# Will this change to a Trainium2 kernel pass its check?

The kernel runs 3 model parts in a row (loftr, citri, dsdec) on the 8 cores of one Trainium2 chip. It is written with Tile and Bass and kept as a source tree under src/, which a build step joins into one file. The check builds it, runs it in the instruction-level simulator with the race detector on, and compares the outputs with a reference. The source before the change passes.

## The change

~~~diff
--- a/src/dsdec/load.py
+++ b/src/dsdec/load.py
@@ -13,9 +13,9 @@
 def early(k):
     return by_heads(k, "w_uk") + whole(k, "w_kv", "dsdec_w_kv") + halves(k, "w_qd", "dsdec_w_q")
 def middle(k):
-    return by_heads(k, "w_uv") + halves(k, "w_gate", "dsdec_w_gate") + whole(k, "w_od", "dsdec_w_o")
+    return by_heads(k, "w_uv") + halves(k, "w_gate", "dsdec_w_gate")
 def late(k):
-    return halves(k, "w_upd", "dsdec_w_up")
+    return whole(k, "w_od", "dsdec_w_o") + halves(k, "w_upd", "dsdec_w_up")
 def last(k):
     down, at, out = k.ins["dsdec_w_down"][:, :].rearrange("(r x) n -> x r n", r=8), 0, []
     for m, size in enumerate(PIECES):
--- a/src/dsdec/run.py
+++ b/src/dsdec/run.py
@@ -3,7 +3,7 @@
 from src.common.names import ACT
 from src.common.sync import Section
 from src.dsdec import absorb, cache, context, ffn, fresh, merge, project, scores
-PIECES = range(12, 15)
+PIECES = range(10, 15)
 LATS = " ".join(f"lat{b}" for b in range(6))
 def turn_cache(k, name, numbers, engines=("act", "dve")):
     with Section(k, name, **cache.touched(numbers, engines)) as s:
@@ -16,14 +16,14 @@
         absorb.fill(k, s, *names)
 def query(k):
     with Section(k, "dsdec_query",
-                 pe="ones land_hsum parts w_sq mean16 squeezed w_ex sqT ident hT1 w_qd0 w_qd1 w_kv qn ukT qnT qr lat5 "
+                 pe="ones land_hsum parts w_sq mean16 squeezed w_ex sqT ident hT1 w_qd0 w_qd1 w_kv qn ukT qnT qr lat4 "
                     "b0 b1 b2 b3 b4 b5 b6 b7",
                  act="vecs2 squeezed gate xdT sqT qnT msg_q latT b1 b2 b5 b6",
                  dve="parts mean vecs2 mean16 gate gls y48 x48 xdT hT1 small qn kvs turns qc qs qr msg_q b0 b1 b3 b4 b7",
                  pool="small half") as s:
         last, gate = pool.run(k, s)
         s.early(last, "w_down0 w_down1 w_down2 w_down3")
-        cache.piece(k, s, 11, "act", bank=2)
+        cache.piece(k, s, 9, "act", bank=2)
         warm.spin(k, 3, bank=5)
         absorb.run(k, s, *project.run(k, s, finish.kept(k, s, gate)))
 def wait_for_queries(k):
--- a/src/loftr/norm_in.py
+++ b/src/loftr/norm_in.py
@@ -24,8 +24,7 @@
         affine = turn.affine_act if c > 1 else turn.affine_dve
         marks.append(affine(k, s, out[:, c, :], views[c // 2][:, c % 2, :], of(k, gain, c), of(k, bias, c)))
     return marks[1], marks[3]
-def run(k, s, *vectors):
-    a, b = normed(k, s, k["xa"][:, :], k["xb"][0:SIDE, :], k["xna"][:, :], k["xnb"][0:SIDE, :])
+def first(k, s, a, b, *vectors):
     wait(k.nc.scalar, *vectors)
     return turned(k, s, k["xna"], k["xnb"], k["hT"], "loftr_g_a", "loftr_b_a", (0, 1), a, b)
 
--- a/src/loftr/run.py
+++ b/src/loftr/run.py
@@ -4,6 +4,7 @@
 from src.common.sync import Section
 from src.dsdec import cache
 from src.loftr import attn_out, handover, keys, mix, mlp, norm_in, query, state
+from src.loftr.config import SIDE
 def front(k):
     with Section(k, "loftr_front",
                  pe="ones vec_rows tap_rows xna xnb hT ident pick bias w_k w_v ka kb vxa vxb b0 b1 b2 b3 b4 b5 b6 b7",
@@ -12,12 +13,14 @@
                  pool="stat_a stat_b half") as s:
         warm.prime(k, s, ACT.Exp)
         warm.spin(k, 8, bank=6)
+        normed = norm_in.normed(k, s, k["xa"][:, :], k["xb"][0:SIDE, :], k["xna"][:, :], k["xnb"][0:SIDE, :])
         early = vectors.turn(k, s, vectors.FIRST, "vec_rows", "vecs", 7)
-        warm.spin(k, 6, bank=6)
+        warm.spin(k, 5, bank=6)
+        keys.biases(k)
+        warm.spin(k, 7, bank=6)
+        ready = norm_in.first(k, s, *normed, early)
+        warm.spin(k, 2, bank=6)
         s.early(vectors.turn(k, s, vectors.TAPS, "tap_rows", "taps", 7, early), "taps")
-        keys.biases(k)
-        warm.spin(k, 4, bank=6)
-        ready = norm_in.run(k, s, early)
         warm.spin(k, 2, bank=6)
         keys.run(k, s, ready)
 def queries(k):
@@ -25,7 +28,7 @@
         query.run(k, s)
 def middle(k):
     with Section(k, "loftr_middle",
-                 pe="land_state ident sx qT mixa mixb mixT xa xb pick bias x2na x2nb h2T hidT xT_lo xT_hi un lat4 lat5 ones vec_rows2 "
+                 pe="land_state ident sx qT mixa mixb mixT xa xb pick bias x2na x2nb h2T hidT xT_lo xT_hi un lat3 lat4 ones vec_rows2 "
                     "b0 b1 b2 b3 b4 b5 b6 b7",
                  act="primed half sx mixT x2a x2b vecs h2T hidT xT_hi edges cstat un hTc vecs2 latT b0 b1 b2 b3 b4 b5 b6 b7",
                  dve="sx inv mixa mixb mixT stats statsb stat_a stat_b x2na x2nb vecs h2T x2a x2b ident taps diag_a xT_lo edges "
@@ -37,11 +40,10 @@
         def piece(*numbers, bank=None):
             for i in numbers:
                 pieces.append(cache.piece(k, s, i, "act", pieces[-1] if pieces else (), bank))
-        mixed = mix.run(k, s, state_in, lambda *read: (attn_out.start(k, *state_in, *read), piece(8), warm.spin(k, 2, bank=6)))
-        h2, x2 = attn_out.run(k, s, mixed, lambda: (warm.spin(k, 3, bank=6), piece(9), warm.spin(k, 3, bank=6)))
+        mixed = mix.run(k, s, state_in, lambda *read: (attn_out.start(k, *state_in, *read), piece(6), warm.spin(k, 2, bank=6)))
+        h2, x2 = attn_out.run(k, s, mixed, lambda: (warm.spin(k, 3, bank=6), piece(7), warm.spin(k, 3, bank=6)))
         hidden = mlp.up(k, s, h2)
-        taps.by_dve(k, s, 0)
-        diag = taps.by_dve(k, s, 1)
+        diag = taps.by_dve(k, s, 0)
         mlp.biases(k, x2)
         vectors.turn(k, s, vectors.SECOND, "vec_rows2", "vecs2", 3, hidden[3])
         y = {("a", 0): mlp.down(k, s, "a", 0, hidden), ("b", 0): mlp.down(k, s, "b", 0), ("a", 1): mlp.down(k, s, "a", 1)}
@@ -58,7 +60,7 @@
         last = conv.convolve(k, s, 3)
         s.early(last, "diag_b")
         warm.spin(k, 3, bank=4)
-        piece(10, bank=5)
+        piece(8, bank=5)
         warm.spin(k, 3, bank=4)
         conv.turned(k, s, *conv.normed(k, s, first, last))
         for mark in (turned, y["b", 1]):
--- a/src/schedule.py
+++ b/src/schedule.py
@@ -50,14 +50,15 @@
     loftr.front(k)
     taps.by_pool(k, 2)
     gather(k, 0, k["land_state"][:, :, :], k["part"][:, :])
-    taps.by_pool(k, 3)
+    for c in (3, 1):
+        taps.by_pool(k, c)
     k.stream.pause("land_state")
     up, down = loftr_load.weights(k, "w_mup", "w_mdown")
     lat = dsdec_load.cache(k)
     k.stream.run("stream_loftr2", [up, down, *lat[5:]])
     k.stream.run("stream_citri", citri_load.weights(k))
     loftr.queries(k)
-    dsdec.turn_cache(k, "cache_a", range(0, 8))
+    dsdec.turn_cache(k, "cache_a", range(0, 6))
     loftr.middle(k)
     rows_from_first(k, 2, k["x48"][:, :, :].rearrange("p c t -> p (c t)"), k["x48s"][:, :, :].rearrange("p c t -> p (c t)"))
     rows_to_first(k, 4, [(lambda r: k.rows0[r], k["y0a"][:, :]), (lambda r: k.tail0[r], k["y0b"][0:32, :])], [k.rows0, k.tail0])
@@ -68,8 +69,9 @@
     gather(k, 1, k["land_hsum"][:, :], k["msg_hsum"][:, :], "R p f -> S (R p) f")
     dsdec.fill(k, "hT1", "sqT", "msg_q", "q32", "p32")
     rows_from_first(k, 3, k["y48"][:, :, :].rearrange("p c t -> p (c t)"), k["y48s"][:, :, :].rearrange("p c t -> p (c t)"), last=True)
+    k.stream.run("stream_gate", dsdec_load.middle(k))
     k.stream.pause("y48")
-    k.stream.run("stream_middle", dsdec_load.middle(k) + dsdec_load.late(k))
+    k.stream.run("stream_up", dsdec_load.late(k))
 def last_layer(k):
     dsdec.turn_uk(k)
     dsdec.query(k)
~~~

## Review

The diff splits norm_in.run into a call to norm_in.normed and a new first, and moves both in src/loftr/run.py. From the hunk in src/loftr/norm_in.py, which tiles, banks and waits do normed and turned use, and where did the wait on the vectors stand?

~~~text
$ cat -n src/loftr/norm_in.py | sed -n '1,40p'
1	from src.common import norms, turn
2	from src.common.sync import wait
3	from src.common.vectors import of
4	from src.loftr.config import EPS, ROWS, SIDE, TOKENS
5	def normed(k, s, xa, xb, outa, outb, ready_a=(), ready_b=()):
6	    root_a = norms.statistics(k, s, [xa], k["stats"], k["stat_a"][:, :], EPS, [ready_a])
7	    root_b = norms.statistics(k, s, [xb], k["statsb"][0:SIDE], k["stat_b"][0:SIDE, :], EPS, [ready_b])
8	    a = norms.centre(k, s, outa, xa, k["stat_a"], root_a)
9	    b = norms.centre(k, s, outb, xb, k["stat_b"][0:SIDE], root_b)
10	    return a, b
11	def turned(k, s, a, b, out, gain, bias, banks, ready_a, ready_b):
12	    nc, marks = k.nc, []
13	    views = [k.bank16(bank)[:, 0:2 * TOKENS].rearrange("p (c t) -> p c t", c=2) for bank in banks]
14	    wait(nc.tensor, ready_a)
15	    for c in range(4):
16	        nc.tensor.transpose(views[c // 2][:, c % 2, 0:ROWS], a[:, 128 * c:128 * c + 128], k["ident"][:, :])
17	    wait(nc.tensor, ready_b)
18	    for c in range(4):
19	        t = nc.tensor.transpose(views[c // 2][:, c % 2, ROWS:TOKENS], b[0:SIDE, 128 * c:128 * c + 128],
20	                                k["ident"][0:SIDE, 0:SIDE])
21	        if c % 2:
22	            wait(nc.scalar if c == 3 else nc.vector, s.pe(t))
23	    for c in range(4):
24	        affine = turn.affine_act if c > 1 else turn.affine_dve
25	        marks.append(affine(k, s, out[:, c, :], views[c // 2][:, c % 2, :], of(k, gain, c), of(k, bias, c)))
26	    return marks[1], marks[3]
27	def run(k, s, *vectors):
28	    a, b = normed(k, s, k["xa"][:, :], k["xb"][0:SIDE, :], k["xna"][:, :], k["xnb"][0:SIDE, :])
29	    wait(k.nc.scalar, *vectors)
30	    return turned(k, s, k["xna"], k["xnb"], k["hT"], "loftr_g_a", "loftr_b_a", (0, 1), a, b)
~~~

The lines show that normed itself takes no vectors, turned uses banks 0 and 1, and only nc.scalar waits on vectors at line 29 while affine_dve handles chunks 0 and 1. Following the import of of in line 3 of norm_in.py and vectors.turn in the diff, which engine writes vecs and taps, and which waits does the turn hold?

~~~text
$ cat -n src/common/vectors.py | sed -n '1,70p'
1	from src.common.arena import Slot
2	from src.common.names import BF16, F32
3	from src.common.sync import wait
4	EARLY = {"loftr_g_a": 4, "loftr_b_a": 4, "loftr_b_q": 4, "loftr_g_m": 4, "loftr_b_m": 4, "loftr_b_mup": 8}
5	LATE = {"citri_g_a0": 8, "citri_b_a0": 8, "citri_b_up0": 16, "citri_b_down0": 8, "citri_b_sq0": 1, "citri_b_ex0": 8,
6	        "citri_ls0": 8, "dsdec_g_a": 16, "dsdec_g_m": 16, "spare": 1}
7	ROWS = EARLY | LATE
8	FIRST, SECOND = sum(EARLY.values()), sum(LATE.values())
9	TAPS = 11 * 8
10	BIAS = [("loftr_b_k", 0), ("loftr_b_v", 0), ("loftr_b_o", 0), ("loftr_b_mdown", 0), ("citri_b_down0", 0),
11	        ("citri_b_down0", 512), ("citri_b_ex0", 0), ("citri_b_ex0", 512)]
12	def slots():
13	    c = "const"
14	    return [
15	        Slot("vec_rows", (128, 128), BF16, c, 2816, "load", "keys"),
16	        Slot("vec_rows2", (128, 128), BF16, c, 256, "load", "mlp"),
17	        Slot("tap_rows", (128, 128), BF16, c, 3072, "load", "taps"),
18	        Slot("vecs", (128, FIRST), F32, c, 3328, "load", "end"),
19	        Slot("vecs2", (128, SECOND), F32, c, 3456, "load", "end"),
20	        Slot("taps", (128, TAPS), F32, c, 3840, "load", "mlp"),
21	        Slot("bias", (4, 512), BF16, c, 4256, "load", "mlp"),
22	        Slot("bias2", (4, 512), BF16, c, 1536, "load", "own_gate"),
23	    ]
24	def of(k, name, i=0, count=1):
25	    at = i
26	    for n, rows in ROWS.items():
27	        if n == name:
28	            break
29	        at += rows
30	    tile, at = ("vecs", at) if name in EARLY else ("vecs2", at - FIRST)
31	    return k[tile][:, at:at + count]
32	def add_bias(k, out, name, i=0, rows=128, cols=slice(0, 512)):
33	    r = BIAS.index((name, 512 * i))
34	    return k.nc.tensor.matmul(out, k["pick"][:, r % 4, 0:rows], k[table(r)][:, cols], start=True, stop=False)
35	def table(r):
36	    return "bias" if r < 4 else "bias2"
37	def rows(k, slot, names):
38	    out, at = [], 0
39	    for name in names:
40	        source = k.ins["citri_b_sq0" if name == "spare" else name][:].rearrange("(r c) -> r c", c=128)
41	        out.append((slot, k[slot][at:at + ROWS[name], :], source))
42	        at += ROWS[name]
43	    return out
44	def bias_rows(k, which):
45	    return [(table(r), k[table(r)][r % 4:r % 4 + 1, :], k.ins[BIAS[r][0]][BIAS[r][1]:BIAS[r][1] + 512].rearrange("(r c) -> r c", r=1))
46	            for r in which]
47	def taps(k):
48	    return [("tap_rows", k["tap_rows"][0:TAPS, :], k.ins["citri_taps0"][:, :].rearrange("j (c e) -> (j c) e", e=128))]
49	def turn(k, s, rows, source, out, bank, *ready):
50	    nc, turned = k.nc, k.bank16(bank)
51	    wait(nc.tensor, *ready)
52	    wait(nc.vector, s.pe(nc.tensor.transpose(turned[:, 0:rows], k[source][0:rows, :], k["ident"][0:rows, 0:rows])))
53	    return s.dve(nc.vector.tensor_copy(k[out][:, :], turned[:, 0:rows]))
~~~

The lines of norm_in.py show that normed calls norms.statistics and norms.centre. The diff moves normed ahead of vectors.turn in src/loftr/run.py. Following line 1 of norm_in.py, on which engines do statistics and centre issue, what do they wait for, and do they read anything that vectors.turn prepares?

~~~text
$ cat -n src/common/norms.py | sed -n '1,50p'
1	from src.common.names import ALU
2	from src.common.sync import wait
3	def statistics(k, s, pieces, stats, out, eps, ready=()):
4	    v, rows = k.nc.vector, out.shape[0]
5	    for i, piece in enumerate(pieces):
6	        wait(v, *(ready[i] if ready else ()))
7	        m = s.dve(v.bn_stats(stats[:, 6 * i:6 * i + 6], piece))
8	    wait(v, m)
9	    m = s.dve(v.bn_aggr(out, stats[:, 0:6 * len(pieces)]))
10	    wait(v, m)
11	    m = s.dve(v.tensor_scalar(out[:, 1:2], out[:, 1:2], eps, None, ALU.add))
12	    return root(k, s, out[:, 1:2], out[:, 1:2], k["half"][0:rows, 0:1], m)
13	def root(k, s, out, x, half, *ready):
14	    wait(k.nc.gpsimd, *ready)
15	    return s.pool(k.nc.gpsimd.tensor_tensor(out, x, half, ALU.pow))
16	def centre(k, s, out, x, stat, *ready):
17	    wait(k.nc.vector, *ready)
18	    return s.dve(k.nc.vector.tensor_scalar(out, x, stat[:, 0:1], stat[:, 1:2], ALU.subtract, ALU.mult))
~~~

The DVE copies vecs and taps out of bank 7 and the TAPS turn's tensor wait takes early; statistics and centre run on DVE with the root on Pool, reading half but no vecs. From the hunk in src/loftr/run.py, what stands in front, queries and middle around the moved lines, and which banks and cache pieces are used there?

~~~text
$ cat -n src/loftr/run.py | sed -n '1,75p'
1	from src.citri import conv, taps
2	from src.common import vectors, warm
3	from src.common.names import ACT
4	from src.common.sync import Section
5	from src.dsdec import cache
6	from src.loftr import attn_out, handover, keys, mix, mlp, norm_in, query, state
7	def front(k):
8	    with Section(k, "loftr_front",
9	                 pe="ones vec_rows tap_rows xna xnb hT ident pick bias w_k w_v ka kb vxa vxb b0 b1 b2 b3 b4 b5 b6 b7",
10	                 act="primed half hT vecs kma kea kmb keb vxa part b1 b4",
11	                 dve="xa xb stats statsb stat_a stat_b xna xnb vecs hT kma kmb kea keb ka kb vxb part b0 b2 b3 b5 b7",
12	                 pool="stat_a stat_b half") as s:
13	        warm.prime(k, s, ACT.Exp)
14	        warm.spin(k, 8, bank=6)
15	        early = vectors.turn(k, s, vectors.FIRST, "vec_rows", "vecs", 7)
16	        warm.spin(k, 6, bank=6)
17	        s.early(vectors.turn(k, s, vectors.TAPS, "tap_rows", "taps", 7, early), "taps")
18	        keys.biases(k)
19	        warm.spin(k, 4, bank=6)
20	        ready = norm_in.run(k, s, early)
21	        warm.spin(k, 2, bank=6)
22	        keys.run(k, s, ready)
23	def queries(k):
24	    with Section(k, "loftr_query", pe="hT w_q b2 b3", act="qm qe", dve="vecs b_q1 qm qe qT b2 b3") as s:
25	        query.run(k, s)
26	def middle(k):
27	    with Section(k, "loftr_middle",
28	                 pe="land_state ident sx qT mixa mixb mixT xa xb pick bias x2na x2nb h2T hidT xT_lo xT_hi un lat4 lat5 ones vec_rows2 "
29	                    "b0 b1 b2 b3 b4 b5 b6 b7",
30	                 act="primed half sx mixT x2a x2b vecs h2T hidT xT_hi edges cstat un hTc vecs2 latT b0 b1 b2 b3 b4 b5 b6 b7",
31	                 dve="sx inv mixa mixb mixT stats statsb stat_a stat_b x2na x2nb vecs h2T x2a x2b ident taps diag_a xT_lo edges "
32	                     "cstats cstat un hTc vecs2 b0 b1 b2 b3 b4 b5 b6 b7",
33	                 pool="stat_a stat_b cstat half xT_lo xT_hi x48s") as s:
34	        state_in = state.run(k, s)
35	        warm.prime(k, s, ACT.Gelu_apprx_tanh)
36	        pieces = []
37	        def piece(*numbers, bank=None):
38	            for i in numbers:
39	                pieces.append(cache.piece(k, s, i, "act", pieces[-1] if pieces else (), bank))
40	        mixed = mix.run(k, s, state_in, lambda *read: (attn_out.start(k, *state_in, *read), piece(8), warm.spin(k, 2, bank=6)))
41	        h2, x2 = attn_out.run(k, s, mixed, lambda: (warm.spin(k, 3, bank=6), piece(9), warm.spin(k, 3, bank=6)))
42	        hidden = mlp.up(k, s, h2)
43	        taps.by_dve(k, s, 0)
44	        diag = taps.by_dve(k, s, 1)
45	        mlp.biases(k, x2)
46	        vectors.turn(k, s, vectors.SECOND, "vec_rows2", "vecs2", 3, hidden[3])
47	        y = {("a", 0): mlp.down(k, s, "a", 0, hidden), ("b", 0): mlp.down(k, s, "b", 0), ("a", 1): mlp.down(k, s, "a", 1)}
48	        _, low = handover.run(k, s, 0, y["a", 0], y["b", 0])
49	        y["b", 1] = mlp.down(k, s, "b", 1)
50	        s.early(("pe", s.count["pe"]), "w_o w_mup w_mdown")
51	        conv.convolve(k, s, 0, low, diag)
52	        turned, high = handover.run(k, s, 1, y["a", 1], y["b", 1])
53	        for half, ready in enumerate((low, high)):
54	            handover.kept(k, s, half, ready)
55	        first = conv.convolve(k, s, 1)
56	        s.early(first, "diag_a")
57	        conv.convolve(k, s, 2, high)
58	        last = conv.convolve(k, s, 3)
59	        s.early(last, "diag_b")
60	        warm.spin(k, 3, bank=4)
61	        piece(10, bank=5)
62	        warm.spin(k, 3, bank=4)
63	        conv.turned(k, s, *conv.normed(k, s, first, last))
64	        for mark in (turned, y["b", 1]):
65	            s.early(mark, "y0a y0b")
~~~

front and the functions it calls use s.early, s.dve and Section, and nothing printed shows what they do. Following the import from src.common.sync in src/dsdec/run.py and src/loftr/run.py, when does early release a tile, and which counts do marks and waits use?

~~~text
$ cat -n src/common/sync.py | sed -n '1,80p'
1	ENGINES = ("pe", "act", "dve", "pool")
2	def lines(tc):
3	    return {e: tc.alloc_semaphore(f"line_{e}") for e in ENGINES}
4	class Section:
5	    def __init__(self, k, name, **uses):
6	        self.k, self.uses, self.done = k, uses, {}
7	        self.count = dict.fromkeys(ENGINES, 0)
8	        self.guard = k.tc.tile_critical(name=name, done=self.done)
9	    def __enter__(self):
10	        self.guard.__enter__()
11	        return self
12	    def __exit__(self, *error):
13	        if error[0] is None:
14	            for e, names in self.uses.items():
15	                assert self.count[e], f"{e} has no mark"
16	                self.early((self.k.lines[e], self.count[e]), names)
17	            assert all(e in self.uses for e in ENGINES if self.count[e]), "an engine's tensors are not listed"
18	        return self.guard.__exit__(*error)
19	    def early(self, mark, names):
20	        mark = (self.k.lines.get(mark[0], mark[0]), mark[1]) if isinstance(mark[0], str) else mark
21	        self.done.setdefault(mark, []).extend(self.k[n][:] for n in names.split())
22	    def _mark(self, engine, inst):
23	        self.count[engine] += 1
24	        inst.then_inc(self.k.lines[engine], 1)
25	        return self.k.lines[engine], self.count[engine]
26	    def pe(self, inst):
27	        return self._mark("pe", inst)
28	    def act(self, inst):
29	        return self._mark("act", inst)
30	    def dve(self, inst):
31	        return self._mark("dve", inst)
32	    def pool(self, inst):
33	        return self._mark("pool", inst)
34	def wait(engine, *marks):
35	    for sem, count in marks:
36	        engine.wait_ge(sem, count)
~~~

The diff moves cache pieces to lower numbers, shrinks the range in cache_a, moves w_od to late, adds a by_pool tap and drops a by_dve one, all without a tile map shown. Which lines of src/ place or touch the lat tiles, the landing of w_od, latT, diag tiles, and the weights of dsdec_load?

~~~text
$ grep -rnE 'PIECES|"lat|lat\{|latT|w_od|w_gate|diag_|by_pool|by_dve|w_upd|stream\.(run|pause)|def biases' src
src/citri/plan.py:12:        Slot("diag_a", (128, 2, TAPS, 256), BF16, "wa", 0, "taps", "conv"),
src/citri/plan.py:13:        Slot("diag_b", (128, 2, TAPS, 256), BF16, "diag", 0, "taps", "conv"),
src/citri/taps.py:5:    return k["diag_a" if c < 2 else "diag_b"][:, c % 2]
src/citri/taps.py:6:def by_pool(k, c):
src/citri/taps.py:7:    with Section(k, f"citri_taps{c}", pool="ident taps " + ("diag_a" if c < 2 else "diag_b")) as s:
src/citri/taps.py:13:def by_dve(k, s, c):
src/main.py:13:        "dsdec_w_gate": (None, ALL),
src/schedule.py:23:    k.stream.run("stream_first", loftr_load.weights(k, "w_k"))
src/schedule.py:31:    k.stream.run("stream_loftr", loftr_load.weights(k, "w_v", "w_q", "w_o") + dsdec_load.cache(k)[0:5])
src/schedule.py:51:    taps.by_pool(k, 2)
src/schedule.py:53:    taps.by_pool(k, 3)
src/schedule.py:54:    k.stream.pause("land_state")
src/schedule.py:57:    k.stream.run("stream_loftr2", [up, down, *lat[5:]])
src/schedule.py:58:    k.stream.run("stream_citri", citri_load.weights(k))
src/schedule.py:66:    k.stream.run("stream_query", citri_load.scale(k) + dsdec_load.early(k))
src/schedule.py:71:    k.stream.pause("y48")
src/schedule.py:72:    k.stream.run("stream_middle", dsdec_load.middle(k) + dsdec_load.late(k))
src/schedule.py:81:    k.stream.pause("land_q")
src/schedule.py:82:    k.stream.run("stream_last", dsdec_load.last(k))
src/schedule.py:92:    k.stream.pause("land_x")
src/common/arena.py:8:    "latn": 27 * KB,
src/common/arena.py:9:    "latt": 30 * KB,
src/loftr/mlp.py:22:def biases(k, *ready):
src/loftr/run.py:30:                 act="primed half sx mixT x2a x2b vecs h2T hidT xT_hi edges cstat un hTc vecs2 latT b0 b1 b2 b3 b4 b5 b6 b7",
src/loftr/run.py:31:                 dve="sx inv mixa mixb mixT stats statsb stat_a stat_b x2na x2nb vecs h2T x2a x2b ident taps diag_a xT_lo edges "
src/loftr/run.py:43:        taps.by_dve(k, s, 0)
src/loftr/run.py:44:        diag = taps.by_dve(k, s, 1)
src/loftr/run.py:56:        s.early(first, "diag_a")
src/loftr/run.py:59:        s.early(last, "diag_b")
src/loftr/keys.py:14:def biases(k):
src/dsdec/config.py:13:PIECES = (128, 128, 96)
src/dsdec/merge.py:32:                                 k["w_od"][:, i, PART * half:PART * half + PART], start=i == 0, stop=i == CHUNKS - 1,
src/dsdec/plan.py:6:    lat = [Slot(f"lat{b}", (128, PASTC, 512), BF16, "latn", 4096 * b, "load", "context") for b in range(SEQS)]
src/dsdec/plan.py:9:                                                      ("w_gate", HID, "diag", 0, "up", "ffn_up"),
src/dsdec/plan.py:10:                                                      ("w_upd", HID, "wa", 14592, "conv", "ffn_up")) for i in range(2)]
src/dsdec/plan.py:12:        Slot("rot", (128, SEQS, PASTC, 64), BF16, "latn", 24576, "load", "cache"),
src/dsdec/plan.py:13:        Slot("latT", (128, SEQS, LATC, 512), BF16, "latt", 0, "cache", "scores"),
src/dsdec/plan.py:14:        Slot("rotT", (64, SEQS, 512), BF16, "latt", 24576, "cache", "scores"),
src/dsdec/plan.py:18:        Slot("w_od", (128, CHUNKS, SLICE), BF16, "cup", 11264, "down", "merge"),
src/dsdec/run.py:6:PIECES = range(12, 15)
(66 lines in all)
~~~

The lines show Section marks count per engine and PIECES holds 10 to 14 in the change. Hazard one: in turned of norm_in.py affine_dve reads vecs, whose DVE copy now follows centre. Others: diag_a filled by Pool earlier, the stream order at y48, cache pieces. Following turn in norm_in.py line 24, does affine_dve itself wait for DVE's own copy?

~~~text
$ cat -n src/common/turn.py | sed -n '1,30p'
1	from src.common.names import ACT, ALU
2	def affine_dve(k, s, out, x, gain, bias):
3	    return s.dve(k.nc.vector.tensor_scalar(out, x, gain, bias, ALU.mult, ALU.add))
4	def affine_act(k, s, out, x, gain, bias):
5	    return s.act(k.nc.scalar.activation(out, x, ACT.Identity, bias=bias, scale=gain))
~~~

The statistics lines wait on DVE's own marks between bn_stats and bn_aggr, so the ordering of one engine with itself decides the vecs hazard of turned in norm_in.py. Following wait(v, m) in src/common/norms.py, what do the docs say about two instructions of one engine that follow each other?

~~~text
$ grep -rnE 'same engine|same-engine|own semaphore|race detector|in order|pipelin|program order|happens.before' docs
(library or docs, not printed)
~~~

The grep of src/ placed the stream and by_pool tap calls in src/schedule.py, which the diff changes in two hunks. Hazards to close: a stream_gate load that could block the y48 rows, diag_a filled before queries. Following those hunks, what stands before and after each stream run and pause?

~~~text
$ cat -n src/schedule.py | sed -n '20,96p'
20	def loads(k):
21	    nc, table = k.nc, consts.tables(k.nc)
22	    consts.load_cast(k, table)
23	    k.stream.run("stream_first", loftr_load.weights(k, "w_k"))
24	    k.rank = nc.partition_id()
25	    own, side = loftr_load.rows(k)
26	    k.stream.group("rows_own", nc.sync, own)
27	    k.stream.group("rows_side", nc.sync, side)
28	    k.stream.group("vectors_early", nc.scalar, vectors.rows(k, "vec_rows", vectors.EARLY))
29	    k.stream.group("taps", nc.scalar, vectors.taps(k))
30	    k.stream.group("bias_early", nc.scalar, vectors.bias_rows(k, range(4)))
31	    k.stream.run("stream_loftr", loftr_load.weights(k, "w_v", "w_q", "w_o") + dsdec_load.cache(k)[0:5])
32	    k.stream.group("vectors_late", nc.sync, vectors.rows(k, "vec_rows2", vectors.LATE) + vectors.bias_rows(k, range(4, 8)))
33	    k.stream.group("tables", nc.sync, consts.rest(k, table) + dsdec_load.constants(k))
34	    loftr_load.fills(k)
35	def store(k, out, landing):
36	    k.nc.sync.dma_start(out=out, in_=landing, cond=k.rank < 1)
37	def run(k):
38	    with k.tc.manual_schedule():
39	        k.stream = Stream(k)
40	        k.rows0, k.tail0, k.rows1 = (k.nc.dram_tensor(name, [8, rows, cols], BF16)[:, :, :] for name, rows, cols in (
41	            ("y0_rows", 128, 512), ("y0_tail", 32, 512), ("y1_rows", 128, 1024)))
42	        landings = [k[n][:] for n in ("land_state", "land_hsum", "x48", "y48")] + [k.rows0, k.tail0]
43	        with open_links(k, landings, 5) as k.links:
44	            first_layers(k)
45	        landings = [k[n][:] for n in ("land_q", "land_k", "land_c", "land_m", "land_x", "land_h", "land_y")]
46	        with open_links(k, landings + [k.rows1], 8) as k.links:
47	            last_layer(k)
48	def first_layers(k):
49	    loads(k)
50	    loftr.front(k)
51	    taps.by_pool(k, 2)
52	    gather(k, 0, k["land_state"][:, :, :], k["part"][:, :])
53	    taps.by_pool(k, 3)
54	    k.stream.pause("land_state")
55	    up, down = loftr_load.weights(k, "w_mup", "w_mdown")
56	    lat = dsdec_load.cache(k)
57	    k.stream.run("stream_loftr2", [up, down, *lat[5:]])
58	    k.stream.run("stream_citri", citri_load.weights(k))
59	    loftr.queries(k)
60	    dsdec.turn_cache(k, "cache_a", range(0, 8))
61	    loftr.middle(k)
62	    rows_from_first(k, 2, k["x48"][:, :, :].rearrange("p c t -> p (c t)"), k["x48s"][:, :, :].rearrange("p c t -> p (c t)"))
63	    rows_to_first(k, 4, [(lambda r: k.rows0[r], k["y0a"][:, :]), (lambda r: k.tail0[r], k["y0b"][0:32, :])], [k.rows0, k.tail0])
64	    for odd in range(2):
65	        k.nc.scalar.dma_start(out=k["y0p"][64 * odd:64 * odd + 64, :], in_=k["y0a"][odd::2, :])
66	    k.stream.run("stream_query", citri_load.scale(k) + dsdec_load.early(k))
67	    citri.hidden(k)
68	    gather(k, 1, k["land_hsum"][:, :], k["msg_hsum"][:, :], "R p f -> S (R p) f")
69	    dsdec.fill(k, "hT1", "sqT", "msg_q", "q32", "p32")
70	    rows_from_first(k, 3, k["y48"][:, :, :].rearrange("p c t -> p (c t)"), k["y48s"][:, :, :].rearrange("p c t -> p (c t)"), last=True)
71	    k.stream.pause("y48")
72	    k.stream.run("stream_middle", dsdec_load.middle(k) + dsdec_load.late(k))
73	def last_layer(k):
74	    dsdec.turn_uk(k)
75	    dsdec.query(k)
76	    dsdec.fill(k, "xs", "mixTd", "hidTd")
77	    scatter(k, 0, k["land_q"][:, :, :], k["msg_q"][:, :, :])
78	    scatter(k, 1, k["land_k"][:, :, :], k["kvs"][:, :], "R (S j) f -> S j R f")
79	    dsdec.wait_for_queries(k)
80	    rows_to_first(k, 7, [(lambda r: k.rows1[r, 0::2, :], k["y1"][0:64, :]), (lambda r: k.rows1[r, 1::2, :], k["y1"][64:128, :])], [k.rows1])
81	    k.stream.pause("land_q")
82	    k.stream.run("stream_last", dsdec_load.last(k))
83	    store(k, k.outs[0][0:1024, :], k.rows0.rearrange("r p f -> (r p) f"))
84	    store(k, k.outs[0][1024:1280, :], k.tail0.rearrange("r p f -> (r p) f"))
85	    dsdec.score(k)
86	    dsdec.attend(k)
87	    scatter(k, 2, k["land_c"][:, :, :], k["msg_c"][:, :, :])
88	    dsdec.values(k)
89	    gather(k, 3, k["land_m"][:, :, :], k["mixTd"][:, :, :].rearrange("p h t -> p (h t)"))
90	    dsdec.out(k)
91	    gather(k, 4, k["land_x"][:, :, :], k["x2s16"][:, :])
92	    k.stream.pause("land_x")
93	    for r in range(0, 8, 2):
94	        store(k, k.outs[1][128 * r:128 * r + 256, :], k.rows1[r:r + 2].rearrange("r p f -> (r p) f"))
95	    dsdec.ffn_up(k)
96	    gather(k, 5, k["land_h"][:, :, :], k["hidTd"][:, :, :].rearrange("p m t -> p (m t)"))
~~~

Lines of turn.py show that affine_dve holds no wait; schedule.py shows the stream order before the change, and the diff puts stream_gate ahead of the y48 pause. The grep pointed to docs/trainium-docs/engines/02-vector-engine.md lines 313 to 354 on DVE following itself. When does a DVE instruction count as held until the earlier ones finish, for a tensor_copy followed by tensor_scalar with vector operands?

~~~text
$ cat -n docs/trainium-docs/engines/02-vector-engine.md | sed -n '310,362p'
(library or docs, not printed)
~~~

Between the vecs copy and affine_dve the PE runs keys.biases of src/loftr/keys.py:14. Does biases hold a wait on the copy, or write banks 0, 1, 6 or 7?

~~~text
$ cat -n src/loftr/keys.py | sed -n '1,60p'
1	from src.common.names import ACT, ALU
2	from src.common.sync import wait
3	from src.common.vectors import add_bias
4	from src.loftr.config import CHUNKS, HEAD, ROWS, TAIL
5	TILES = {"a": (0, ROWS), "b": (ROWS, TAIL)}
6	BANKS = {"ka": 2, "kb": 3, "va": 4, "vb": 5}
7	def project(k, s, what, ready):
8	    first, rows = TILES[what[1]]
9	    out, weight = k.bank(BANKS[what])[0:rows, :], k["w_" + what[0]]
10	    wait(k.nc.tensor, *ready)
11	    for c in range(CHUNKS):
12	        m = k.nc.tensor.matmul(out, k["hT"][:, c, first:first + rows], weight[:, c, :], start=False, stop=c == CHUNKS - 1)
13	    return s.pe(m)
14	def biases(k):
15	    for what, bank in BANKS.items():
16	        rows = TILES[what[1]][1]
17	        add_bias(k, k.bank(bank)[0:rows, :], "loftr_b_" + what[0], rows=rows)
18	def run(k, s, ready):
19	    nc = k.nc
20	    done = {what: project(k, s, what, ready if what == "ka" else ()) for what in BANKS}
21	    low, expd, key = {}, {}, {}
22	    for t, (_, rows) in TILES.items():
23	        wait(nc.vector, done["k" + t])
24	        low[t] = s.dve(nc.vector.tensor_scalar(k["km" + t][0:rows, :], k.bank(BANKS["k" + t])[0:rows, :], 0.0, None, ALU.min))
25	        wait(nc.scalar, low[t])
26	        expd[t] = s.act(nc.scalar.activation(k["ke" + t][0:rows, :], k["km" + t][0:rows, :], ACT.Exp))
27	    for t, (_, rows) in TILES.items():
28	        wait(nc.vector, expd[t])
29	        key[t] = s.dve(nc.vector.scalar_tensor_tensor(k["k" + t][0:rows, :], k.bank(BANKS["k" + t])[0:rows, :], 1.0,
30	                                                      k["ke" + t][0:rows, :], ALU.add, ALU.max))
31	    wait(nc.scalar, done["va"])
32	    va = s.act(nc.scalar.copy(k["vxa"][:, :, 0:HEAD], k.bank(BANKS["va"]).rearrange("p (h e) -> p h e", e=HEAD)))
33	    wait(nc.vector, done["vb"])
34	    vb = s.dve(nc.vector.tensor_copy(k["vxb"][0:TAIL, :, 0:HEAD], k.bank(BANKS["vb"])[0:TAIL, :].rearrange("p (h e) -> p h e", e=HEAD)))
35	    state(k, s, (key["a"], va), (key["b"], vb))
36	def state(k, s, ready_a, ready_b):
37	    nc = k.nc
38	    out = [k.bank(b)[:, 0:260].rearrange("p (c n) -> p c n", c=2) for b in (0, 1)]
39	    for t, ready in (("a", ready_a), ("b", ready_b)):
40	        rows = TILES[t][1]
41	        wait(nc.tensor, *ready)
42	        for i in range(CHUNKS):
43	            m = nc.tensor.matmul(out[i // 2][:, i % 2, :], k["k" + t][0:rows, 128 * i:128 * i + 128],
44	                                 k["vx" + t][0:rows, 2 * i:2 * i + 2, :], start=t == "a" and i % 2 == 0,
45	                                 stop=t == "b", skip_group_check=True)
46	            if t == "b" and i % 2:
47	                wait(nc.scalar if i == 3 else nc.vector, s.pe(m))
48	    part = k["part"][:, :].rearrange("p (c n) -> p c n", c=CHUNKS)
49	    for half in range(2):
50	        for lo, cols in ((0, slice(0, 65)), (64, slice(65, 130))):
51	            to, source = part[lo:lo + 64, 2 * half:2 * half + 2, :], out[half][lo:lo + 64, :, cols]
52	            if half:
53	                s.act(nc.scalar.copy(to, source))
54	            else:
55	                s.dve(nc.vector.tensor_copy(to, source))
~~~

Plan lines printed so far place diag_a at offset 0 of wa from taps to conv, and w_gate over diag_b in diag; schedule.py now fills diag_a chunk 1 before loftr.queries. Which slots of src/ lie in wa, diag and cup and until which phase, what is the phase order, and which arguments does spin take?

~~~text
$ grep -rnE '"(wa|diag|cup)", |PHASES|"taps", "|def spin|def pause|w_uv|numbers|def piece' src
src/citri/plan.py:7:    out = [Slot(f"w_up{i}", (128, CHUNKS, 512), BF16, "cup", 8192 * i, "load", "up") for i in range(4)]
src/citri/plan.py:12:        Slot("diag_a", (128, 2, TAPS, 256), BF16, "wa", 0, "taps", "conv"),
src/citri/plan.py:13:        Slot("diag_b", (128, 2, TAPS, 256), BF16, "diag", 0, "taps", "conv"),
src/main.py:11:        "dsdec_w_uv": (None, ALL, None),
src/schedule.py:15:ORDER = ["load", "norm_in", "keys", "cache", "query", "taps", "state", "mix", "attn_out", "mlp", "handover", "conv", "uk", "uk_out",
src/common/warm.py:2:def spin(k, count, bank=7):
src/common/stream.py:18:    def pause(self, landing):
src/loftr/plan.py:43:        Slot("w_q", (128, 4, 512), BF16, "wa", 0, "load", "query"),
src/loftr/plan.py:44:        Slot("w_k", (128, 4, 512), BF16, "wa", 4096, "load", "keys"),
src/loftr/plan.py:45:        Slot("w_v", (128, 4, 512), BF16, "wa", 8192, "load", "keys"),
src/loftr/plan.py:46:        Slot("w_o", (128, 4, 512), BF16, "wa", 12288, "load", "attn_out"),
src/loftr/plan.py:47:        Slot("w_mup", (128, 4, 1024), BF16, "wa", 16384, "load", "mlp"),
src/loftr/plan.py:48:        Slot("w_mdown", (128, 8, 512), BF16, "wa", 24576, "load", "mlp"),
src/loftr/run.py:37:        def piece(*numbers, bank=None):
src/loftr/run.py:38:            for i in numbers:
src/dsdec/merge.py:21:            m = nc.tensor.matmul(out[:, h, :], k["w_uv"][:, c, h, :], land[:, h, c], start=c == 0, stop=c == LATC - 1,
src/dsdec/plan.py:8:             for n, cols, region, at, first, last in (("w_qd", OWN_HEADS * QUERY, "wa", 0, "up", "project"),
src/dsdec/plan.py:9:                                                      ("w_gate", HID, "diag", 0, "up", "ffn_up"),
src/dsdec/plan.py:10:                                                      ("w_upd", HID, "wa", 14592, "conv", "ffn_up")) for i in range(2)]
src/dsdec/plan.py:15:        Slot("w_kv", (128, CHUNKS, KV), BF16, "wa", 12288, "conv", "project"),
src/dsdec/plan.py:16:        Slot("w_uk", (128, LATC, OWN_HEADS, 128), BF16, "wa", 30720, "conv", "uk"),
src/dsdec/plan.py:17:        Slot("ukT", (128, OWN_HEADS, 512), BF16, "wa", 30720, "uk_out", "absorb"),
src/dsdec/plan.py:18:        Slot("w_od", (128, CHUNKS, SLICE), BF16, "cup", 11264, "down", "merge"),
src/dsdec/plan.py:19:        Slot("w_uv", (128, LATC, OWN_HEADS, 128), BF16, "wa", 25856, "conv", "mix_d"),
src/dsdec/plan.py:25:    w, c, d = "work", "cup", "cdown"
src/dsdec/run.py:8:def turn_cache(k, name, numbers, engines=("act", "dve")):
src/dsdec/run.py:9:    with Section(k, name, **cache.touched(numbers, engines)) as s:
src/dsdec/run.py:10:        cache.pieces(k, s, numbers, engines)
src/dsdec/run.py:57:    with Section(k, "dsdec_values", pe="ones land_c w_uv b1 b7", dve="mixTd b1") as s:
src/dsdec/cache.py:6:def piece(k, s, i, engine, last=(), bank=None):
src/dsdec/cache.py:23:def pieces(k, s, numbers, engines=("act", "dve")):
src/dsdec/cache.py:25:    for n, i in enumerate(numbers):
src/dsdec/cache.py:30:def touched(numbers, engines=("act", "dve")):
src/dsdec/cache.py:32:    for n, i in enumerate(numbers):
src/dsdec/load.py:16:    return by_heads(k, "w_uv") + halves(k, "w_gate", "dsdec_w_gate") + whole(k, "w_od", "dsdec_w_o")
~~~

The lines of keys.py show biases holds no wait and uses banks 2 to 5; this result shows that spin takes k, count and bank; w_q takes bytes 0 to 4096 of wa, w_k and w_v 4096 to 12288. The body of spin, the stream code, cache.py and the citri TAPS constant were not read. Does the unordered vecs read after its DVE copy decide the result?

## Verdict

1. The change moves norm_in.normed ahead of the FIRST vectors.turn in front. DVE copies vecs (vectors.py:53); turned then reads them on DVE as gain and bias (norm_in.py:25, turn.py:3).
2. Before, statistics and centre stood between. The DVE waits on DVE marks later than early (norms.py:8, 10) thereby covered the vecs copy.
3. Now those waits precede the copy. turned makes PE wait for centre's marks a and b, both older than early. DVE waits for PE transposes (norm_in.py:22). The wait on early goes to nc.scalar; the TAPS turn's PE wait (vectors.py:51) comes after turned. keys.biases (keys.py:14-17) holds no wait on the copy; spin's signature carries no mark, its body is unread.
4. Copy and affine_dve take full-partition views, likely all starting in quadrant 0, and likely nothing else orders the read behind the copy. The race likely fires on vecs.
5. diag_a chunk 1 is now filled before queries. If citri's TAPS is 11, it starts at 11*256*2 = 5632, above w_q's 4096, over w_k and w_v, which front uses. TAPS there was not read: open, weighed low.
6. w_od, which stays after the y48 pause, and w_gate, which moves ahead of it, stay open because the stream code was not read; likely harmless. Cache numbering is open too, though its lists shift consistently.

Forecast: data race.

## The check

~~~text
tile_stack_loftr_citri_dsdec.py: 47 modules, 1689 lines
E   concourse.bass_interp.WorkerRaceCondition: Worker process crashed during simulation: 1 (exit code 1), 2 (exit code 1), 3 (exit code 1), 4 (exit code 1), 5 (exit code 1), 6 (exit code 1), 7 (exit code 1), 8 (exit code 1)
E   Worker 1 raised bass_rust.RaceCondition: Single-core race (core 0)
E   READ(timed_kernel/vecs_106) without proper synchronization with prior op WRITE(timed_kernel/vecs_106) which is DVE instruction #11, but this READ is only synchronized with DVE instructions through #10.
E   Prior Instruction I-390 : DVE TensorCopy wait:S[line_pe]>=1 out=[dt.float32@timed_kernel/vecs_106_set:[[28, 128], [1, 28]]] in=[dt.bfloat16@bank7_set:[[1024, 128], [1, 28]]]  update:S[line_dve]++1 layer=timed_kernel
E   Current Instruction I-420 : DVE TensorScalarPtr wait:S[line_pe]>=2 out=[dt.bfloat16@timed_kernel/hT_115_set:[[680, 128], [1, 170]]] in=[dt.bfloat16@bank0_set:[[1024, 128], [1, 170]], dt.float32@timed_kernel/vecs_106_set:[[28, 128], [1, 1]], dt.float32@timed_kernel/vecs_106_set+4:[[28, 128], [1, 1]]] op0=AluOpType.mult reverse0=False op1=AluOpType.add reverse1=False apply_transpose=False is_tensor_scalar_addr=False is_scalar_tensor_tensor=False is_tensor_tensor_scan=False negate_second_output=False  update:S[line_dve]++1 layer=timed_kernel
E   Prior WRITE AP: PhysicalAccessPattern(ap=[[28, 128], [1, 28]], offset=0, dtype=dt.float32, dynamic_ap_info=None, memref='timed_kernel/vecs_106', memsetref='timed_kernel/vecs_106_set', shape_register=None, bass_ap=None)
E   Current READ AP: PhysicalAccessPattern(ap=[[28, 128], [1, 1]], offset=0, dtype=dt.float32, dynamic_ap_info=None, memref='timed_kernel/vecs_106', memsetref='timed_kernel/vecs_106_set', shape_register=None, bass_ap=None)
E   Shadow view of prior WRITE:58
E   Shadow view of current READ:78
E   Prior Instruction Traceback:
E     File "test_sim_stack_loftr_citri_dsdec.py", line 1161, in test_tile_stack_loftr_citri_dsdec
E       _rtest()
E     File "test_sim_stack_loftr_citri_dsdec.py", line 867, in test_tile_stack_loftr_citri_dsdec
E       _ret = tile_stack_loftr_citri_dsdec_kernel(tc, ins, outs)
E     File "src/main.py:18, in tile_stack_loftr_citri_dsdec_kernel
E       schedule__run(common_kernel__Kernel(tc, ins, outs, schedule__slots(), schedule__ORDER))
E     File "src/schedule.py:44, in schedule__run
E       schedule__first_layers(k)
E     File "src/schedule.py:50, in schedule__first_layers
E       loftr_run__front(k)
E     File "src/loftr/run.py:17, in loftr_run__front
E       early = common_vectors__turn(k, s, common_vectors__FIRST, "vec_rows", "vecs", 7)
E     File "src/common/vectors.py:53, in common_vectors__turn
E       return s.dve(nc.vector.tensor_copy(k[out][:, :], turned[:, 0:rows]))
E   Current Instruction Traceback:
E     File "test_sim_stack_loftr_citri_dsdec.py", line 1161, in test_tile_stack_loftr_citri_dsdec
E       _rtest()
E     File "test_sim_stack_loftr_citri_dsdec.py", line 867, in test_tile_stack_loftr_citri_dsdec
E       _ret = tile_stack_loftr_citri_dsdec_kernel(tc, ins, outs)
E     File "src/main.py:18, in tile_stack_loftr_citri_dsdec_kernel
E       schedule__run(common_kernel__Kernel(tc, ins, outs, schedule__slots(), schedule__ORDER))
E     File "src/schedule.py:44, in schedule__run
E       schedule__first_layers(k)
E     File "src/schedule.py:50, in schedule__first_layers
E       loftr_run__front(k)
E     File "src/loftr/run.py:21, in loftr_run__front
E       ready = loftr_norm_in__first(k, s, *normed, early)
E     File "src/loftr/norm_in.py:29, in loftr_norm_in__first
E       return loftr_norm_in__turned(k, s, k["xna"], k["xnb"], k["hT"], "loftr_g_a", "loftr_b_a", (0, 1), a, b)
E     File "src/loftr/norm_in.py:25, in loftr_norm_in__turned
...
E     File "src/common/turn.py:3, in common_turn__affine_dve
E       return s.dve(k.nc.vector.tensor_scalar(out, x, gain, bias, common_names__ALU.mult, common_names__ALU.add))
E   caused by RuntimeError: in instruction I-420: OpDebugInfo(OpDebugInfoData { op_name: None, tensorizer_id: None, filename: Some("tile_stack_loftr_citri_dsdec.py"), lineno: Some(1180), bass_funcname: Some("common_turn__affine_dve"), kernel_name: Some("test_tile_stack_loftr_citri_dsdec:timed_kernel"), 
E   (The other workers' errors are in this exception's `raised`, and on stderr.)
1 failed
~~~

## Finding the cause

The run reported a READ of vecs by DVE I-420 against DVE instruction 11, the copy I-390, so the unordered vecs read did decide the result. The stop in loftr_front leaves the diag_a, stream and cache points untested. Does a DVE wait on vectors, beside the nc.scalar wait in norm_in.first, order the read, and does the rest then pass?

The message names DVE instruction I-420, the affine of turn.py:3 reached from norm_in.py:25, which reads vecs, and I-390, the copy of vectors.py:53, which is DVE instruction 11, while the read is synchronized with DVE only through 10. I-420 waits for line_pe >= 2. In the change, normed stands ahead of vectors.turn in src/loftr/run.py, so the waits of DVE on its own marks in norms.py:8 and 10 precede the copy. turned makes the PE transposes wait for centre's marks, which are older than early. norm_in.first passes early to nc.scalar alone, and keys.biases adds no wait. Moving normed ahead of the turn thus removed the order that statistics had given the DVE half of the affine.

~~~diff
--- a/src/loftr/norm_in.py
+++ b/src/loftr/norm_in.py
@@ -26,5 +26,6 @@
     return marks[1], marks[3]
 def first(k, s, a, b, *vectors):
     wait(k.nc.scalar, *vectors)
+    wait(k.nc.vector, *vectors)
     return turned(k, s, k["xna"], k["xnb"], k["hT"], "loftr_g_a", "loftr_b_a", (0, 1), a, b)
 
~~~

The race on vecs should be gone, because DVE waits for the mark of its own copy before the first affine; the copy stands earlier on DVE, so this wait closes no cycle. The check likely passes; the diag_a chunk, the stream order and the cache pieces remain unproven until the run ends.

~~~text
tile_stack_loftr_citri_dsdec.py: 47 modules, 1690 lines
Relative error of output 0 in the simulator: 2.714e-03
Relative error of output 1 in the simulator: 3.326e-03
Relative error of output 2 in the simulator: 4.614e-03
1 passed
~~~

## Why

In src/loftr/run.py the change puts normed ahead of the FIRST vectors.turn, whose DVE copy writes vecs, and the TAPS turn behind norm_in.first. Before, the TAPS turn (PE waited on early, DVE on PE) and statistics (norms.py:8 and 10, later line_dve marks) ordered DVE behind the copy. Now neither stands between copy and affine; turned's transposes wait for older marks, and norm_in.first hands early to nc.scalar alone. The run raised RaceCondition on vecs: the copy is DVE instruction 11, the read synchronized through 10. A DVE wait on vectors in norm_in.first made the check pass; the two moves were not tried apart.

To carry away: in loftr_front the DVE affine's read of vecs held where DVE had waited for the copy's mark or a later DVE mark, and failed where its waits reached older DVE marks only.

Read before the verdict: src/loftr/norm_in.py:1-40, src/common/vectors.py:1-70, src/common/norms.py:1-50, src/loftr/run.py:1-75, src/common/sync.py:1-80, src/common/turn.py:1-30, src/schedule.py:20-96, docs/trainium-docs/engines/02-vector-engine.md:310-362, src/loftr/keys.py:1-60.
